# Will this change to a Trainium2 kernel pass its check?

The kernel runs 3 model parts in a row (qformer, siglip, santa) on the 8 cores of one Trainium2 chip. It is written with Tile and Bass and kept as a source tree under src/, which a build step joins into one file. The check builds it, runs it in the instruction-level simulator with the race detector on, and compares the outputs with a reference. The source before the change passes.

## The change

~~~diff
--- a/src/common/exchange.py
+++ b/src/common/exchange.py
@@ -23,6 +23,15 @@
                 self.cc.remote_dma(dst, src, remote_sem=self.slots[name], **route)
             total = len(sends) * engines(route)
         self.cc.wait_inc(self.slots[name], total, acquire=list(self.posts[name]))
+    def share(self, name, own, slots):
+        for arm in self.kit.tc.SwitchCoreId([mybir.EngineType.Pool], n=NODE):
+            total = 0
+            for away in (1, 2, 3):
+                other = lambda by: arm.logical // CORES * CORES + (arm.logical % CORES + by) % CORES
+                route = self.route(arm.logical, other(2 * away))
+                self.cc.remote_dma(slots(4 - away), own, remote_sem=self.slots[name], **route)
+                total += engines(self.route(other(2 * away), arm.logical))
+        self.cc.wait_inc(self.slots[name], total, acquire=list(self.posts[name]))
     def to_first(self, name, sends):
         slot = self.slots[name]
         for arm in self.kit.tc.SwitchCoreId([mybir.EngineType.Pool], n=NODE):
--- a/src/common/mesh.py
+++ b/src/common/mesh.py
@@ -5,7 +5,7 @@
     **{f"qformer_w_{n}": (None, QUAD) for n in ("q", "k", "v", "cq", "ck", "cv", "up")},
     **{f"qformer_b_{n}": (QUAD,) for n in ("q", "k", "v", "cq", "ck", "cv", "up")},
     "qformer_w_down": (QUAD, None),
-    "qformer_mem": ("hbm", None),
+    "qformer_mem": (EIGHTH, None),
     **{f"siglip_w_{n}": (None, EIGHTH) for n in ("q", "k", "v")},
     **{f"siglip_b_{n}": (EIGHTH,) for n in ("q", "k", "v")},
     "siglip_w_up": (None, QUAD),
--- a/src/qformer/layer.py
+++ b/src/qformer/layer.py
@@ -11,30 +11,32 @@
         warm(s, 9, 7)
         turned = selfattn.turn(s, plan)
         scores, v_0, v_1 = selfattn.project(s, plan, turned)
-        evacs = [source.turn(s, plan, 0, 2, "act")]
         exps, v_1 = selfattn.soften(s, plan, scores, v_1)
+        pieces, out = ((range(8), 2, "act"), (range(8, 11), 3, "dve")), []
         def fill(h):
+            if h < 2:
+                out.append(source.turn(s, plan, *pieces[h]))
             if h == 0:
-                evacs.append(source.turn_rest(s, plan, 0, 3, "dve"))
-            if h == 2:
-                evacs.append(source.turn(s, plan, 1, 7, "dve"))
-        marks, _, mixed = selfattn.mix(s, plan, exps, (v_0, v_1), fill)
-        out = [evac() for evac in evacs]
-        later = [
-            source.turn(s, plan, 2, 4, "act"),
-            source.turn(s, plan, 3, 0, "dve"),
-            source.turn_rest(s, plan, 2, 5, "act"),
-        ]
-        out += [evac() for evac in later]
-        for mark, bank in zip(out, (2, 3, 7, 4, 0, 5)):
-            s.banks([mark], bank)
+                out[0] = out[0]()
+        p_turned = selfattn.turn_p(s, plan, exps, fill)
+        out[1] = out[1]()
+        s.keep(out, plan.memT, plan.mem)
+        s.banks(out[:1], 2)
+        s.banks(out[1:], 3)
+        s.banks(p_turned, 4, 0, 5, 7)
+        s.keep([v_0, v_1], plan.v)
+        s.keep(p_turned, plan.pT)
+        s.rest(plan.xs, plan.x, plan.xqT, plan.xsT, plan.w_q, plan.w_k, plan.w_v, plan.q_a, plan.q_b, plan.k_a, plan.k_b)
+        s.rest(plan.p, plan.b_q, plan.b_k, *plan.soft.tensors, consts.eye, consts.zeros)
+        s.banks([v_1], 1)
+        s.banks(exps, 6)
+    wires.share("rows", plan.memT[:, 0, :, :], lambda slot: plan.memT[:, slot, :, :])
+    with section(kit, "self_mix") as s:
+        marks, mixed = selfattn.mix(s, plan)
         s.keep(mixed, plan.mix1)
         s.banks([mixed[0]], 6)
         s.banks([mixed[1]], 1)
-        s.keep([marks[2]], plan.xs, plan.x, plan.xqT, plan.xsT, plan.w_q, plan.w_k, plan.w_v)
-        s.keep([marks[2]], plan.q_a, plan.q_b, plan.k_a, plan.k_b)
-        s.keep([marks[2]], plan.v, plan.p, plan.pT, plan.b_q, plan.b_k, plan.b_v)
-        s.rest(*plan.mem, plan.memT, *plan.soft.tensors, consts.eye, consts.zeros)
+        s.rest(plan.v, plan.pT, plan.b_v)
     wires.post("mix1", [gather(plan.all1[:, :, :], plan.mix1[:, :], ROWS)])
 def source_keys(kit, plan, wires, stream):
     with section(kit, "source_keys") as s:
--- a/src/qformer/loads.py
+++ b/src/qformer/loads.py
@@ -11,8 +11,7 @@
     mem = ins["qformer_mem"]
     yield "x", plan.xs, [(plan.xs[:, :, :], ins["qformer_x"].rearrange("(i p) n -> p i n", p=128))]
     yield from (load(by_blocks, name) for name in ("w_k", "w_q", "w_v"))
-    for i, rows in enumerate(plan.mem):
-        yield f"mem{i}", rows, [(rows[:, :], mem[i * 128 : (i + 1) * 128, :])]
+    yield "mem", plan.mem, [(plan.mem[:, :], mem)]
     yield load(by_blocks, "w_ck")
     yield "w_o", plan.w_o, mix_rows(plan.w_o, ins["qformer_w_o"])
     yield load(by_blocks, "w_cv")
--- a/src/qformer/plan.py
+++ b/src/qformer/plan.py
@@ -28,8 +28,8 @@
             setattr(self, name, tensor)
         wide = {"cp": bf(128, c.HEADS, c.SOURCE), "cpT": bf(128, c.HEADS * 8, c.HALF)}
         self.cp, self.cpT = lay("act", wide, at=3 * c.DIM * 2).values()
-        self.mem = [kit.place(f"mem{i}", "a0", 2 * c.SOURCE_DIM * i, [128, c.SOURCE_DIM]) for i in range(4)]
-        after = {"memT": bf(128, c.SOURCE_TILES, c.OWN), "w_2": bf(128, c.SOURCE_TILES, 128), "v_2": bf(128, c.OWN)}
+        self.mem = kit.place("mem", "a0", 0, [128, c.SOURCE_DIM])
+        after = {"memT": bf(128, 4, c.SOURCE_TILES, 128), "w_2": bf(128, c.SOURCE_TILES, 128), "v_2": bf(128, c.OWN)}
         self.memT, self.w_2, self.v_2 = lay("a1", after).values()
         self.w_ck, self.w_cv, self.w_o, self.w_co = lay(
             "a2",
@@ -81,6 +81,7 @@
             setattr(self, name, tensor)
     def posts(self):
         return {
+            "rows": [self.memT[:, 1:4, :, :]],
             "keys a": [self.ck_a[:, 1, :]],
             "keys b": [self.ck_b[:, 1, :]],
             "values": [self.cv[:, 4:8, :]],
--- a/src/qformer/selfattn.py
+++ b/src/qformer/selfattn.py
@@ -53,9 +53,9 @@
     exps = [expo(s, soft, h, p[:, h, :], scores[h][0], [tops[h]]) for h in range(3)]
     v_out = copy(s, "act", plan.v[:, 1, :], v_1[0], [v_1[1]])
     return exps, v_out
-def mix(s, plan, exps, v_marks, fill):
+def turn_p(s, plan, exps, fill):
     kit, soft, p = s.kit, plan.soft, plan.p
-    banks, engines, turned = (4, 0, 5), ("dve", "dve", "act"), []
+    banks, turned = (4, 0, 5), []
     for h in range(3):
         done = inverse(s, soft, slice(h, h + 1), [exps[h]])
         shared = share(s, "dve", soft, h, p[:, h, :], [done])
@@ -63,12 +63,14 @@
         moves = [(tiles[:, kt * 128 : (kt + 1) * 128], p[:, h, kt * 128 : (kt + 1) * 128]) for kt in range(2)]
         flipped = flips(s, moves, [shared])
         fill(h)
-        turned.append((engines[h], plan.pT[:, 2 * h : 2 * h + 2, :].rearrange("p k n -> p (k n)"), tiles, [flipped]))
+        turned.append(("dve", plan.pT[:, 2 * h : 2 * h + 2, :].rearrange("p k n -> p (k n)"), tiles, [flipped]))
         if h:
             turned[h - 1] = copy(s, *turned[h - 1])
     turned[2] = copy(s, *turned[2])
-    marks = [mix_head(s, MIX, plan.v, plan.pT, 2, h, [turned[h], *v_marks]) for h in range(3)]
-    return marks, turned, finish_mix(s, MIX, marks, plan.b_v, plan.mix1)
+    return turned
+def mix(s, plan):
+    marks = [mix_head(s, MIX, plan.v, plan.pT, 2, h, ()) for h in range(3)]
+    return marks, finish_mix(s, MIX, marks, plan.b_v, plan.mix1)
 MIX = (6, 1)
 def mix_head(s, banks, v, p_turned, tiles, h, after):
     low, high = slice(0, 64), slice(64, 128)
--- a/src/qformer/source.py
+++ b/src/qformer/source.py
@@ -2,18 +2,15 @@
 from src.qformer import config as c
 K = c.SOURCE_TILES
 LOW, HIGH = slice(0, 64), slice(64, 128)
-def turn(s, plan, m, bank, engine, after=()):
-    spots = s.kit.bf16(bank).rearrange("p (k n) -> p k n", k=8)
-    flipped = flips(s, [(spots[:, k, :], plan.mem[m][:, k::K]) for k in range(8)], after)
-    return lambda: copy(s, engine, plan.memT[:, 0:8, m * 128 : (m + 1) * 128], spots, [flipped])
-def turn_rest(s, plan, m, bank, engine, after=()):
-    spots = s.kit.bf16(bank)[:, : 6 * 128].rearrange("p (k n) -> p k n", k=3)
-    moves = [(spots[:, k, i * 128 : (i + 1) * 128], plan.mem[m + i][:, 8 + k :: K]) for i in range(2) for k in range(3)]
-    flipped = flips(s, moves, after)
-    return lambda: copy(s, engine, plan.memT[:, 8:11, m * 128 : (m + 2) * 128], spots, [flipped])
+def turn(s, plan, tiles, bank, engine):
+    spots = s.kit.bf16(bank)[:, : 128 * len(tiles)].rearrange("p (k n) -> p k n", n=128)
+    flipped = flips(s, [(spots[:, i, :], plan.mem[:, k::K]) for i, k in enumerate(tiles)])
+    return lambda: copy(s, engine, plan.memT[:, 0, tiles[0] : tiles[-1] + 1, :], spots, [flipped])
+def blocks(out):
+    return out.rearrange("p (m n) -> p m n", m=4)
 def keys(s, plan, bank):
     out = s.kit.f32(bank)
-    done = chain(s, out, [(plan.w_ck[:, t, 0:128], plan.memT[:, t, :]) for t in range(K)])
+    done = chain(s, blocks(out), [(plan.w_ck[:, t, 0:128], plan.memT[:, :, t, :]) for t in range(K)])
     return add_col(s, "dve", plan.ck_a[:, 0, :], out, plan.b_ck[:, 0:1], [done])
 def pair_weights(s, plan):
     pool = s.kit.pool
@@ -21,7 +18,7 @@
     return s.op("pool", (), pool.tensor_copy, plan.w_2[:, :, 64:128], plan.w_cv[:, :, 128:192])
 def third_head(s, plan, bank, paired):
     out = s.kit.f32(bank)
-    done = chain(s, out, [(plan.w_2[:, t, :], plan.memT[:, t, :]) for t in range(K)], [paired])
+    done = chain(s, blocks(out), [(plan.w_2[:, t, :], plan.memT[:, :, t, :]) for t in range(K)], [paired])
     k_out = lambda: add_col(s, "act", plan.ck_b[:, 0, :], out[LOW, :], plan.b_ck[LOW, 1:2], [done])
     return lambda: (k_out(), copy(s, "dve", plan.v_2[HIGH, :], out[HIGH, :], [done]))
 def turn_back(s, plan, bank):
@@ -31,8 +28,8 @@
 def values(s, plan, m, bank, engine):
     out = s.kit.f32(bank)
     for i in range(2):
-        at = slice((m + i) * 128, (m + i + 1) * 128)
-        done = chain(s, out[:, i * 128 : (i + 1) * 128], [(plan.memT[:, t, at], plan.w_cv[:, t, 0:128]) for t in range(K)])
+        pairs = [(plan.memT[:, m + i, t, :], plan.w_cv[:, t, 0:128]) for t in range(K)]
+        done = chain(s, out[:, i * 128 : (i + 1) * 128], pairs)
     spots = out[:, 0:256].rearrange("p (i n) -> p i n", i=2)
     return lambda: copy(s, engine, plan.cv[:, m : m + 2, 0:128], spots, [done])
 def swap(plan, name):
~~~

## Review

The diff adds share() to src/common/exchange.py: each core sends its own turned piece to three others and then calls wait_inc on slot "rows". This look is to find out how route, engines, slots, posts and the existing send helpers work there, and how the waits acquire the posted tiles.

~~~text
$ cat -n src/common/exchange.py | sed -n '1,75p'
1	from concourse import mybir
2	from concourse.libnrt import PhysicalAddress, get_dma_mask_from_physical, logical_to_physical_core_id
3	from src.common.mesh import CORES
4	GROUP = [list(range(CORES))]
5	NODE = 128
6	class Exchange:
7	    def __init__(self, kit, posts):
8	        self.kit, self.posts = kit, posts
9	        shared = [ap for aps in posts.values() for ap in aps]
10	        self.context = kit.tc.collective(replica_groups=GROUP, shared_outs=shared, sems=len(posts))
11	        self.cc = self.context.__enter__()
12	        self.slots = dict(zip(posts, self.cc.sems, strict=True))
13	    def post(self, name, sends):
14	        total = 0
15	        for kind, dst, src, pattern, sizes in sends:
16	            form = {kind: pattern, "sizes": sizes}
17	            total += self.cc.remote_dma_broadcast_einops(dst, src, remote_sem=self.slots[name], **form)
18	        self.cc.wait_inc(self.slots[name], total, acquire=list(self.posts[name]))
19	    def swap(self, name, sends):
20	        for arm in self.kit.tc.SwitchCoreId([mybir.EngineType.Pool], n=NODE):
21	            route = self.route(arm.logical, arm.logical ^ 1)
22	            for dst, src in sends:
23	                self.cc.remote_dma(dst, src, remote_sem=self.slots[name], **route)
24	            total = len(sends) * engines(route)
25	        self.cc.wait_inc(self.slots[name], total, acquire=list(self.posts[name]))
26	    def to_first(self, name, sends):
27	        slot = self.slots[name]
28	        for arm in self.kit.tc.SwitchCoreId([mybir.EngineType.Pool], n=NODE):
29	            rank = arm.logical % CORES
30	            for dst, src in sends(rank):
31	                self.cc.remote_dma(dst, src, remote_sem=slot, **self.route(arm.logical, arm.logical - rank))
32	            if rank == 0:
33	                total = sum(len(sends(r)) * engines(self.route(r, 0)) for r in range(CORES))
34	                self.cc.wait_inc(slot, total, acquire=list(self.posts[name]))
35	    @staticmethod
36	    def route(here, there):
37	        source, target = logical_to_physical_core_id(here), logical_to_physical_core_id(there)
38	        address = PhysicalAddress.from_phys(target)
39	        mask = get_dma_mask_from_physical(source, target)
40	        return {"pid": address.pnc, "routing_id": address.rid, "dma_engine_mask": mask}
41	    def close(self):
42	        self.context.__exit__(None, None, None)
43	def engines(route):
44	    return bin(route["dma_engine_mask"]).count("1")
45	def gather(dst, src, pattern, **sizes):
46	    return "repeat", dst, src, pattern, sizes
47	def scatter(dst, src, pattern, **sizes):
48	    return "rearrange", dst, src, pattern, sizes
~~~

exchange.py showed that remote_dma writes the peer's tile with a slot per post name, and that wait_inc acquires the posted tiles; the file itself writes out no wait for a receiver to be ready. share() sends core r+2s into slot s. This look asks how mesh.py defines EIGHTH and the axis "hbm", so whether same-parity cores hold the old 512 rows.

~~~text
$ cat -n src/common/mesh.py | sed -n '1,60p'
1	QUAD = ("core_a", "core_b")
2	EIGHTH = ("core_a", "core_b", "hbm")
3	CORES = 8
4	SHARDS = {
5	    **{f"qformer_w_{n}": (None, QUAD) for n in ("q", "k", "v", "cq", "ck", "cv", "up")},
6	    **{f"qformer_b_{n}": (QUAD,) for n in ("q", "k", "v", "cq", "ck", "cv", "up")},
7	    "qformer_w_down": (QUAD, None),
8	    "qformer_mem": ("hbm", None),
9	    **{f"siglip_w_{n}": (None, EIGHTH) for n in ("q", "k", "v")},
10	    **{f"siglip_b_{n}": (EIGHTH,) for n in ("q", "k", "v")},
11	    "siglip_w_up": (None, QUAD),
12	    "siglip_b_up": (QUAD,),
13	    "siglip_w_down": (QUAD, None),
14	    **{f"santa_w_{n}": (None, EIGHTH) for n in ("q", "k", "v", "o")},
15	    **{f"santa_b_{n}": (EIGHTH,) for n in ("q", "k", "v", "o")},
16	    "santa_k_past": (EIGHTH, None, None, None),
17	    "santa_v_past": (EIGHTH, None, None, None),
18	}
~~~

The diff changes plan.mem to one tile in "a0" and memT to a [128, 4, SOURCE_TILES, 128] tile in "a1" that peers now write remotely. This look asks, from src/qformer/plan.py, what else is laid over "a0" and "a1", and at which offsets.

~~~text
$ cat -n src/qformer/plan.py | sed -n '1,80p'
1	from src.common.arena import BF16, F32
2	from src.common.norm import Stats
3	from src.common.softmax import Soft
4	from src.qformer import config as c
5	class Plan:
6	    def __init__(self, kit):
7	        bf = lambda *shape: (list(shape), BF16)
8	        lay = kit.line_up
9	        for name, tensor in lay(
10	            "act",
11	            {
12	                "xs": bf(128, 2, c.DIM),
13	                "x": bf(128, c.DIM),
14	                "xqT": bf(128, c.TILES, c.HALF),
15	                "w_q": bf(128, c.TILES, c.COLS),
16	                "w_k": bf(128, c.TILES, c.COLS),
17	                "w_v": bf(128, c.TILES, c.COLS),
18	                "xsT": bf(128, c.TILES, c.POSITIONS),
19	                "q_a": bf(128, c.HALF),
20	                "q_b": bf(64, c.HALF),
21	                "k_a": bf(128, c.POSITIONS),
22	                "k_b": bf(64, c.POSITIONS),
23	                "v": bf(128, 2, c.COLS),
24	                "p": bf(128, c.HEADS, c.POSITIONS),
25	                "pT": bf(128, c.HEADS * 2, c.HALF),
26	            },
27	        ).items():
28	            setattr(self, name, tensor)
29	        wide = {"cp": bf(128, c.HEADS, c.SOURCE), "cpT": bf(128, c.HEADS * 8, c.HALF)}
30	        self.cp, self.cpT = lay("act", wide, at=3 * c.DIM * 2).values()
31	        self.mem = [kit.place(f"mem{i}", "a0", 2 * c.SOURCE_DIM * i, [128, c.SOURCE_DIM]) for i in range(4)]
32	        after = {"memT": bf(128, c.SOURCE_TILES, c.OWN), "w_2": bf(128, c.SOURCE_TILES, 128), "v_2": bf(128, c.OWN)}
33	        self.memT, self.w_2, self.v_2 = lay("a1", after).values()
34	        self.w_ck, self.w_cv, self.w_o, self.w_co = lay(
35	            "a2",
36	            {
37	                "w_ck": bf(128, c.SOURCE_TILES, c.COLS),
38	                "w_cv": bf(128, c.SOURCE_TILES, c.COLS),
39	                "w_o": bf(128, c.TILES, c.DIM),
40	                "w_co": bf(128, c.TILES, c.DIM),
41	            },
42	        ).values()
43	        self.w_up, self.w_down = lay("a3", {"w_up": bf(128, c.TILES, c.HIDDEN), "w_down": bf(128, c.TILES, c.DIM)}).values()
44	        self.ck_a, self.ck_b, self.cv = lay(
45	            "kv", {"ck_a": bf(128, 2, c.OWN), "ck_b": bf(64, 2, c.OWN), "cv": bf(128, 8, c.COLS)}
46	        ).values()
47	        self.w_cq, self.mixT, self.xn, self.x1T, self.x2T, self.hid, self.cq_a, self.cq_b = lay(
48	            "row",
49	            {
50	                "w_cq": bf(128, c.TILES, c.COLS),
51	                "mixT": bf(128, c.TILES, c.HALF),
52	                "xn": bf(128, c.DIM),
53	                "x1T": bf(128, c.TILES, c.HALF),
54	                "x2T": bf(128, c.TILES, c.HALF),
55	                "hid": bf(128, c.TILES, c.HALF),
56	                "cq_a": bf(128, c.HALF),
57	                "cq_b": bf(64, c.HALF),
58	            },
59	        ).values()
60	        self.rows, self.wide = lay("act", {"rows0": ([32, c.DIM], F32), "wide0": bf(32, c.NEXT)}, at=12288).values()
61	        self.wire(kit)
62	        self.vectors(kit)
63	    def wire(self, kit):
64	        bf = lambda *shape: (list(shape), BF16)
65	        placed = kit.line_up(
66	            "wire",
67	            {
68	                "mix1": bf(128, c.COLS),
69	                "all1": bf(128, 8, c.COLS),
70	                "mix2": bf(128, c.COLS),
71	                "all2": bf(128, 8, c.COLS),
72	                "part": bf(128, c.DIM),
73	                "parts": bf(128, c.DIM),
74	                "xn0T": bf(128, 32 * c.NEXT // 128),
75	                "all_xn0T": bf(128, 8, 32 * c.NEXT // 128),
76	                "y0": bf(32, c.DIM),
77	                "all_y0": bf(128, 2, c.DIM),
78	            },
79	        )
80	        for name, tensor in placed.items():
~~~

mesh.py maps hbm as the last of EIGHTH; plan.py puts memT at the start of "a1", w_2 and v_2 after it, mem at "a0" offset 0. Still open: whether other stages live in "a0" or "a1" and early remote writes. This look asks how layer.py orders sections and whom the keep, banks and rest calls name.

~~~text
$ cat -n src/qformer/layer.py | sed -n '1,78p'
1	from src.common.exchange import gather, scatter
2	from src.common.matmul import preload, warm
3	from src.common.order import section
4	from src.qformer import close, cross, fold, mlp, selfattn, source
5	from src.siglip import config as after
6	ROWS = "R p n -> S p R n"
7	FIRST = (6, 1)
8	def self_attention(kit, plan, wires):
9	    consts = kit.consts
10	    with section(kit, "self_attention") as s:
11	        warm(s, 9, 7)
12	        turned = selfattn.turn(s, plan)
13	        scores, v_0, v_1 = selfattn.project(s, plan, turned)
14	        evacs = [source.turn(s, plan, 0, 2, "act")]
15	        exps, v_1 = selfattn.soften(s, plan, scores, v_1)
16	        def fill(h):
17	            if h == 0:
18	                evacs.append(source.turn_rest(s, plan, 0, 3, "dve"))
19	            if h == 2:
20	                evacs.append(source.turn(s, plan, 1, 7, "dve"))
21	        marks, _, mixed = selfattn.mix(s, plan, exps, (v_0, v_1), fill)
22	        out = [evac() for evac in evacs]
23	        later = [
24	            source.turn(s, plan, 2, 4, "act"),
25	            source.turn(s, plan, 3, 0, "dve"),
26	            source.turn_rest(s, plan, 2, 5, "act"),
27	        ]
28	        out += [evac() for evac in later]
29	        for mark, bank in zip(out, (2, 3, 7, 4, 0, 5)):
30	            s.banks([mark], bank)
31	        s.keep(mixed, plan.mix1)
32	        s.banks([mixed[0]], 6)
33	        s.banks([mixed[1]], 1)
34	        s.keep([marks[2]], plan.xs, plan.x, plan.xqT, plan.xsT, plan.w_q, plan.w_k, plan.w_v)
35	        s.keep([marks[2]], plan.q_a, plan.q_b, plan.k_a, plan.k_b)
36	        s.keep([marks[2]], plan.v, plan.p, plan.pT, plan.b_q, plan.b_k, plan.b_v)
37	        s.rest(*plan.mem, plan.memT, *plan.soft.tensors, consts.eye, consts.zeros)
38	    wires.post("mix1", [gather(plan.all1[:, :, :], plan.mix1[:, :], ROWS)])
39	def source_keys(kit, plan, wires, stream):
40	    with section(kit, "source_keys") as s:
41	        started = close.residual(s, FIRST, plan.b_o, plan.x)
42	        a = source.keys(s, plan, 2)
43	        s.op("pool", (), kit.pool.tensor_copy, plan.norm_a[:, :, :], plan.norm_a16[:, :, :])
44	        gate = s.gate(a)
45	        s.keep([a], plan.ck_a)
46	        s.banks([a], 2)
47	        s.keep([started], plan.x, plan.b_o, kit.consts.eye, kit.consts.ones)
48	        s.banks([started], *FIRST)
49	        s.rest(plan.memT, plan.w_ck, plan.b_ck, plan.norm_a, plan.norm_a16)
50	    stream.batch("vec1", gate)
51	    wires.swap("keys a", source.swap(plan, "keys a"))
52	def first_close(kit, plan, wires, stream):
53	    with section(kit, "first_pick") as s:
54	        picked = close.pick(s, plan, plan.all1)
55	        s.keep(picked, plan.mixT)
56	        s.rest(plan.all1)
57	    with section(kit, "first_close") as s:
58	        paired = source.pair_weights(s, plan)
59	        projected = close.project(s, plan, FIRST, plan.mixT, plan.w_o)
60	        gate = s.gate(projected[1])
61	        evac = []
62	        fill = lambda: evac.append(source.third_head(s, plan, 4, paired))
63	        normed = close.norm(s, plan, FIRST, (0, 3), projected, plan.x1T, plan.norm_a, fill)
64	        out = evac[0]()
65	        s.keep(out[:1], plan.ck_b)
66	        s.keep(out[1:], plan.v_2)
67	        s.banks(out, 4)
68	        s.keep([normed[2], normed[5]], plan.x1T)
69	        s.banks([normed[2]], 0)
70	        s.banks([normed[5]], 3)
71	        s.banks([normed[2], normed[5]], *FIRST)
72	        s.rest(plan.mixT, plan.xn, plan.w_o, plan.w_ck, plan.w_cv, plan.w_2, plan.memT, plan.b_ck)
73	        s.rest(plan.norm_a, *plan.stats.tensors, kit.consts.eye, kit.consts.power)
74	    stream.batch("vec2", gate)
75	    wires.swap("keys b", source.swap(plan, "keys b"))
76	SCORES = (4, 5, 6, 7, 0, 1)
77	CROSS_MIX = (5, 6)
78	def cross_start(kit, plan, wires):
~~~

layer.py showed the old section covering the attention, its mix and all turns of mem, then wires.post("mix1") on the exchange; source_keys reads memT. The new code splits the section and exchanges between. This look asks what section, keep, banks and rest in src/common/order.py, imported on line 3, wait for and release.

~~~text
$ cat -n src/common/order.py | sed -n '1,80p'
1	from contextlib import contextmanager
2	ENGINES = ("pe", "act", "dve", "pool")
3	RING = 8
4	VECTORS = 5
5	class Lines:
6	    def __init__(self, tc):
7	        names = [*ENGINES, *(f"load{k}" for k in range(RING)), *(f"vec{k}" for k in range(VECTORS))]
8	        self.semaphores = {name: tc.alloc_semaphore(name) for name in names}
9	        self.gate, self.opened = tc.alloc_semaphore("gate"), 0
10	def whole(tensor):
11	    return tensor[tuple(slice(None) for _ in tensor.shape)]
12	class Section:
13	    def __init__(self, kit, lines, done):
14	        self.kit, self.lines, self.done = kit, lines, done
15	        self.count, self.reached = {}, {}
16	        self.engines = {"pe": kit.pe, "act": kit.act, "dve": kit.dve, "pool": kit.pool, "sp": kit.sp}
17	    def mark(self, line, ins, by=1):
18	        ins.then_inc(self.lines[line], by)
19	        self.count[line] = self.count.get(line, 0) + by
20	        return line, self.count[line]
21	    def wait(self, engine, *marks):
22	        for mark in marks:
23	            line, n = mark
24	            if self.reached.get((engine, line), 0) < n:
25	                self.engines[engine].wait_ge(self.lines[line], n)
26	                self.reached[engine, line] = n
27	    def op(self, engine, after, call, *args, **kwargs):
28	        self.wait(engine, *after)
29	        return self.mark(engine, call(*args, **kwargs))
30	    def gate(self, *marks):
31	        self.wait("pool", *marks)
32	        lines = self.kit.lines
33	        self.kit.pool.nop().then_inc(lines.gate, 1)
34	        lines.opened += 1
35	        return lines.opened
36	    def keep(self, marks, *tensors):
37	        for line, n in marks:
38	            self.done.setdefault((self.lines[line], n), []).extend(whole(t) for t in tensors)
39	    def rest(self, *tensors):
40	        self.keep([*self.count.items()], *tensors)
41	    def banks(self, marks, *numbers):
42	        self.keep(marks, *(self.kit.arena.banks[k] for k in numbers))
43	@contextmanager
44	def section(kit, name):
45	    done = {}
46	    with kit.tc.tile_critical(name=name, done=done):
47	        s = Section(kit, kit.lines.semaphores, done)
48	        yield s
49	        s.rest()
~~~

order.py showed marks per engine line, and done maps a semaphore count to tensors released then. Open hazards: early remote writes into "a1", bytes of "a0" that mem1 to mem3 held, key order by slot, pool order. This look asks who else places in "a0" or "a1", who calls self_attention, and where Exchange is made.

~~~text
$ grep -rnE '"a0"|"a1"|self_attention|source_keys|Exchange\(|\.posts\(|norm_a16|"hbm"|qformer_mem' src
src/schedule.py:34:        wires = Exchange(kit, one.posts())
src/schedule.py:37:        qformer.self_attention(kit, one, wires)
src/schedule.py:38:        qformer.source_keys(kit, one, wires, stream)
src/schedule.py:45:        wires = Exchange(kit, two.posts(one))
src/schedule.py:52:        wires = Exchange(kit, three.posts(two))
src/common/mesh.py:2:EIGHTH = ("core_a", "core_b", "hbm")
src/common/mesh.py:8:    "qformer_mem": ("hbm", None),
src/common/arena.py:7:    "a0": 22528,
src/common/arena.py:8:    "a1": 22528,
src/qformer/layer.py:8:def self_attention(kit, plan, wires):
src/qformer/layer.py:10:    with section(kit, "self_attention") as s:
src/qformer/layer.py:39:def source_keys(kit, plan, wires, stream):
src/qformer/layer.py:40:    with section(kit, "source_keys") as s:
src/qformer/layer.py:43:        s.op("pool", (), kit.pool.tensor_copy, plan.norm_a[:, :, :], plan.norm_a16[:, :, :])
src/qformer/layer.py:49:        s.rest(plan.memT, plan.w_ck, plan.b_ck, plan.norm_a, plan.norm_a16)
src/qformer/plan.py:31:        self.mem = [kit.place(f"mem{i}", "a0", 2 * c.SOURCE_DIM * i, [128, c.SOURCE_DIM]) for i in range(4)]
src/qformer/plan.py:33:        self.memT, self.w_2, self.v_2 = lay("a1", after).values()
src/qformer/plan.py:96:        items |= dict.fromkeys(("norm_a16", "norm_c16"), ([128, 2, c.TILES], BF16))
src/qformer/loads.py:7:    return [*heads("b_k", (0,)), *heads("b_q", (0,))], heads("b_v"), [*heads("b_ck"), b_o, *columns(ins, plan.norm_a16, "a")]
src/qformer/loads.py:11:    mem = ins["qformer_mem"]
src/siglip/layer.py:10:        columns = s.op("pool", (), kit.pool.tensor_copy, plan.norm_a[:, :, :], plan.norm_a16[:, :, :])
src/siglip/layer.py:26:        s.rest(plan.norm_a, plan.norm_a16, plan.pack.cols, *plan.soft.tensors)
src/siglip/plan.py:13:            **lay("a1", {"s_w_up": bf(128, c.TILES, c.HIDDEN)}),
src/siglip/plan.py:14:            **lay("a0", {"s_w_down": bf(128, c.HIDDEN_TILES, c.DIM)}),
src/siglip/plan.py:38:        vectors |= {"s_norm_a16": bf(128, 2, c.TILES), "s_norm_a": ([128, 2, c.TILES], F32)}
src/siglip/plan.py:39:        self.b_o, self.b_down, self.norm_a16, self.norm_a = lay("vec", vectors, at).values()
src/siglip/loads.py:24:        yield column(plan.norm_a16, plan.norm_a16[:, i, :], ins["siglip_" + name])
~~~

The grep showed "a0" and "a1" reused only by siglip's s_w_down and s_w_up, each 22528 bytes in arena.py, and three Exchange constructions in src/schedule.py with self_attention called on line 37. This look asks what precedes and follows each Exchange, whether it is closed, and when the siglip plan is placed.

~~~text
$ cat -n src/schedule.py | sed -n '1,66p'
1	from concourse import mybir
2	from concourse.bass import ds
3	from src.common.arena import Arena
4	from src.common.consts import Consts
5	from src.common.exchange import Exchange
6	from src.common.kit import Kit
7	from src.common.matmul import preload
8	from src.common.order import section
9	from src.common.stream import Stream, small
10	from src.qformer import layer as qformer
11	from src.qformer.loads import early_vectors
12	from src.qformer.loads import late_vectors as qformer_vectors
13	from src.qformer.loads import source as qformer_source
14	from src.qformer.plan import Plan as QformerPlan
15	from src.santa import layer as santa
16	from src.santa.loads import late_vectors as santa_vectors
17	from src.santa.loads import source as santa_source
18	from src.santa.plan import Plan as SantaPlan
19	from src.santa.plan import constants as santa_constants
20	from src.siglip import layer as siglip
21	from src.siglip.loads import late_vectors as siglip_vectors
22	from src.siglip.loads import source as siglip_source
23	from src.siglip.plan import Plan as SiglipPlan
24	def run(tc, ins, outs):
25	    with tc.nc.sbuf_tensor("slab", [128, Arena.total()], mybir.dt.uint8):
26	        kit = Kit(tc, ins, outs, tc.nc.sbuf_base - Arena.total())
27	        kit.consts = Consts(kit)
28	        one = QformerPlan(kit)
29	        two = SiglipPlan(kit, one.end)
30	        three = SantaPlan(kit, two.end)
31	        loads = [*qformer_source(kit, one), *siglip_source(kit, two), *santa_source(kit, three)]
32	        vectors = [*qformer_vectors(kit, one, two.pack), *siglip_vectors(kit, two), *santa_vectors(kit, three)]
33	        stream = Stream(kit, between(loads, vectors, "w_co"))
34	        wires = Exchange(kit, one.posts())
35	        start(kit, one, two, three)
36	        stream.batch("w_o")
37	        qformer.self_attention(kit, one, wires)
38	        qformer.source_keys(kit, one, wires, stream)
39	        qformer.first_close(kit, one, wires, stream)
40	        qformer.cross_start(kit, one, wires)
41	        qformer.cross_attention(kit, one, wires, stream)
42	        qformer.feed_forward(kit, one, wires, stream, two.pack)
43	        qformer.hand_over(kit, one, wires, stream)
44	        wires.close()
45	        wires = Exchange(kit, two.posts(one))
46	        qformer.rows_out(kit, one, wires)
47	        siglip.attend(kit, two, wires, stream, one.all_xn0T)
48	        siglip.feed_forward(kit, two, wires, stream, one.all_y0)
49	        qformer.output(kit, one)
50	        siglip.hand_over(kit, two, wires, stream, three)
51	        wires.close()
52	        wires = Exchange(kit, three.posts(two))
53	        siglip.rows_out(kit, two, wires)
54	        santa.columns(kit, three, wires, two.all_xn3T)
55	        santa.attend(kit, three, wires)
56	        siglip.output(kit, two)
57	        santa.finish(kit, three, wires, two.x2_cols)
58	        wires.close()
59	        santa.output(kit, three)
60	def between(loads, vectors, name):
61	    at = [load[0] for load in loads].index(name) + 1
62	    return [*loads[:at], ("vec2", None, vectors), *loads[at:]]
63	def start(kit, one, two, three):
64	    with section(kit, "start") as s:
65	        zeros = kit.consts.fill(s)
66	        kit.read_half("dve")
~~~

schedule.py showed that Exchange opens on line 34 before start and closes on line 44, while loads of siglip share one stream. So memT now is in shared_outs until line 44, and s_w_up lies over it. This look asks where lib/concourse defines collective, shared_outs and wait_inc.

~~~text
$ grep -rnE 'shared_outs|def collective\(|def wait_inc|def remote_dma\(|class .*Collective' lib/concourse
(library or docs, not printed)
~~~

The grep pointed to lib/concourse/tile.py: class TileCollectiveContext at line 603, its shared_outs field at line 692 and wait_inc at line 727. This look asks what entering and leaving the collective does to a tensor in shared_outs.

~~~text
$ cat -n lib/concourse/tile.py | sed -n '603,680p'
(library or docs, not printed)
~~~

Lines 603 to 680 showed that the ready signal and transfers keep Pool program order, that a ready signal waits, among other things, for arrivals already announced on its ring slots unless these were settled, and that sends use slots. The new "rows" post adds a slot. This look asks how lines 681 to 760 treat shared_outs, wait_inc and slot reuse.

~~~text
$ cat -n lib/concourse/tile.py | sed -n '681,760p'
(library or docs, not printed)
~~~

Lines 727 to 760 showed that acquired buffers are guarded for this core's later accesses and that, where arms of a core switch announce different totals, a dependent past the join is held to the greatest of them. Lines 681 to 760 did not show slot reuse. This look asks where the ring of collective semaphores is sized and where the DMA mask that share() counts through engines() is computed.

~~~text
$ grep -rnE 'def get_dma_mask_from_physical|def logical_to_physical_core_id|COLLECTIVE[A-Z_]*SEM[A-Z_]* *[:=]|[A-Z_]*SEM[A-Z_]*COLLECTIVE[A-Z_]* *[:=]|_collective_sem[a-z_]*(:.*)? = |ring of collective|collective (semaphore )?ring|num_collective_sem|n_collective_sem|collective_ring' lib/concourse
(library or docs, not printed)
~~~

The grep pointed to libnrt.py line 702 for the mask, to tile_slot_turns.py line 1 for a refusal of a ring slot on which two holders within a single TileContext count, and gave no ring size. One slot more shifts those of the collectives at schedule.py lines 45 and 52. This look asks when lines 1 to 80 refuse such sharing.

~~~text
$ cat -n lib/concourse/tile_slot_turns.py | sed -n '1,80p'
(library or docs, not printed)
~~~

Lines 1 to 80 of tile_slot_turns.py showed that the file refuses a slot on which two holders within a single TileContext count, but not the full rule or the ring size. Still open: DMA mask counts by arm, bank 7, other references to the old mem names. The question for the run is whether any of these fires.

## Verdict

1. The change loads 128 memory rows per core instead of 512, turns them into memT slot 0, sends that slot to the three same-parity cores, and splits self_attention in two sections.
2. Values: share() puts core r+2s (mod 8) in slot s. Same-parity cores hold four blocks and the swap with logical ^ 1 (exchange.py:21) likely brings the other four. Keys and values use the same slot order, so the rotation likely cancels in attention.
3. Early remote writes: memT opens "a1" (plan.py:33). The grep showed siglip's s_w_up there as well. The Exchange opens before start (schedule.py:34), and its ready signal and transfers keep Pool order (tile.py:603-622). Remote slots 1:4 and local slot 0 are disjoint.
4. Read before arrival: formerly local evacuations ordered the reads. Now wait_inc names memT[:, 1:4] in acquire=, so what a core reads from or writes to those slots afterwards is held until the announced arrivals are in (tile.py:739-741). Own slot 0 is kept under the marks in out.
5. Count: total is taken from the last arm, and the wait follows the join. Equal mask counts across arms are likely by symmetry; libnrt.py:702 was not read, so this stays open and weighs most.
6. Ring slots: each Exchange closes before the next opens (schedule.py:44-52). Slot sharing likely stays ordered, but the ring size was not read.
7. Bank 7 and mem-name references were not closed. No failure was found on the lines read.

Forecast: passes.

## The check

~~~text
tile_stack_qformer_siglip_santa.py: 39 modules, 1792 lines
Relative error of output 0 in the simulator: 4.842e-03
Relative error of output 1 in the simulator: 5.893e-03
Relative error of output 2 in the simulator: 6.633e-03
1 passed
~~~

## What the pass rests on

The run passed with errors of 4.842e-03 to 6.633e-03, so bank 7, the mask counts and the mem names did not fire, without showing why. The count and acquire in share() now guard reads of slots 1 to 3. This look asks where SemaphoreRace and RaceCondition are defined in lib/concourse, as a lowered count would likely surface there.

~~~text
$ grep -rnE 'SemaphoreRace|class RaceCondition|raise RaceCondition|semaphore race' lib/concourse
(library or docs, not printed)
~~~

share() counts the arrivals of three senders and acquires the posted tile. This look asks where memT is named across src/ after the change, to learn what reads the received slots.

~~~text
$ grep -rnE 'memT|total \+?= |"rows"' src
src/common/exchange.py:14:        total = 0
src/common/exchange.py:17:            total += self.cc.remote_dma_broadcast_einops(dst, src, remote_sem=self.slots[name], **form)
src/common/exchange.py:24:            total = len(sends) * engines(route)
src/common/exchange.py:28:            total = 0
src/common/exchange.py:33:                total += engines(self.route(other(2 * away), arm.logical))
src/common/exchange.py:42:                total = sum(len(sends(r)) * engines(self.route(r, 0)) for r in range(CORES))
src/qformer/cross.py:43:    total = s.op("dve", exps, kit.dve.tensor_tensor, col(2), col(0), col(1), kit.ALU.add)
src/qformer/layer.py:23:        s.keep(out, plan.memT, plan.mem)
src/qformer/layer.py:33:    wires.share("rows", plan.memT[:, 0, :, :], lambda slot: plan.memT[:, slot, :, :])
src/qformer/layer.py:51:        s.rest(plan.memT, plan.w_ck, plan.b_ck, plan.norm_a, plan.norm_a16)
src/qformer/layer.py:74:        s.rest(plan.mixT, plan.xn, plan.w_o, plan.w_ck, plan.w_cv, plan.w_2, plan.memT, plan.b_ck)
src/qformer/layer.py:99:        s.rest(plan.x1T, plan.w_cq, plan.b_cq, plan.ck_a, plan.v_2, plan.w_cv, plan.memT, kit.consts.eye)
src/qformer/source.py:8:    return lambda: copy(s, engine, plan.memT[:, 0, tiles[0] : tiles[-1] + 1, :], spots, [flipped])
src/qformer/source.py:13:    done = chain(s, blocks(out), [(plan.w_ck[:, t, 0:128], plan.memT[:, :, t, :]) for t in range(K)])
src/qformer/source.py:21:    done = chain(s, blocks(out), [(plan.w_2[:, t, :], plan.memT[:, :, t, :]) for t in range(K)], [paired])
src/qformer/source.py:31:        pairs = [(plan.memT[:, m + i, t, :], plan.w_cv[:, t, 0:128]) for t in range(K)]
src/qformer/plan.py:32:        after = {"memT": bf(128, 4, c.SOURCE_TILES, 128), "w_2": bf(128, c.SOURCE_TILES, 128), "v_2": bf(128, c.OWN)}
src/qformer/plan.py:33:        self.memT, self.w_2, self.v_2 = lay("a1", after).values()
src/qformer/plan.py:84:            "rows": [self.memT[:, 1:4, :, :]],
~~~

The greps pointed to race_detector.pyi lines 41 and 42, where SemaphoreRace is a kind of RaceCondition, and to source.py lines 13, 21 and 31 as readers of memT slots. This look asks whether race_detector.pyi says when a wait that any of three senders can satisfy is reported.

~~~text
$ cat -n lib/concourse/race_detector.pyi | sed -n '1,70p'
(library or docs, not printed)
~~~

Lines 1 to 70 of race_detector.pyi named the reports but did not show when a wait that any of three senders can satisfy is reported. In share(), line 33 of exchange.py adds the engines of three routes. The question for the run is how the check ends when just the last of these is counted.

Line 33 of exchange.py sums the arrivals of all three senders into the count of slot "rows". With the last route alone counted, the wait is met once any subset of the increments reaches that number, so nothing proves that slots 1 to 3 of memT have landed when source.keys reads them (source.py:13). Different senders' increments can then meet the wait, which the race detector likely reports as a semaphore race, ahead of any report on the bytes themselves.

~~~diff
--- a/src/common/exchange.py
+++ b/src/common/exchange.py
@@ -30,7 +30,7 @@
                 other = lambda by: arm.logical // CORES * CORES + (arm.logical % CORES + by) % CORES
                 route = self.route(arm.logical, other(2 * away))
                 self.cc.remote_dma(slots(4 - away), own, remote_sem=self.slots[name], **route)
-                total += engines(self.route(other(2 * away), arm.logical))
+                total = engines(self.route(other(2 * away), arm.logical))
         self.cc.wait_inc(self.slots[name], total, acquire=list(self.posts[name]))
     def to_first(self, name, sends):
         slot = self.slots[name]
~~~

The build likely succeeds and the run likely ends in SemaphoreRace, on a wait for the semaphore of slot "rows" ahead of the reads of memT in source_keys.

~~~text
tile_stack_qformer_siglip_santa.py: 39 modules, 1792 lines
E   concourse.bass_interp.WorkerFailure: Worker process crashed during simulation: 1 (exit code 1), 5 (exit code 1)
E   Worker 1 raised RuntimeError: Attempt to read data for sbuf tensor timed_kernel/memT_121 (id: 34) accessed memory that's partially uninitialized [len(self.mem_ids) = 158]
E   caused by RuntimeError: in instruction I-890: OpDebugInfo(OpDebugInfoData { op_name: None, tensorizer_id: None, filename: Some("tile_stack_qformer_siglip_santa.py"), lineno: Some(263), bass_funcname: Some("common_matmul__chain"), kernel_name: Some("test_tile_stack_qformer_siglip_santa:timed_kernel"), 
E   (The other workers' errors are in this exception's `raised`, and on stderr.)
1 failed
~~~

## Why

In share() of src/common/exchange.py, line 33 adds the engines of three incoming routes into the count for slot "rows", and wait_inc announces that count with memT[:, 1:4] in acquire=. With the full count the check passed. With only that line changed, so that just the last route counted, worker 1 raised a partially uninitialized read of memT_121 in common_matmul__chain. This isolates the count; the runs do not isolate the acquire list, the section split or the entry barrier.

The verdict was right; the forecast for the break slipped in naming SemaphoreRace, since the printed error came from the uninitialized-read check, not the race detector.

In these runs, reads of tiles written by peers held where the announced count covered all the sends into them, and failed where it covered one route of three.

Read before the verdict: src/common/exchange.py:1-75, src/common/mesh.py:1-60, src/qformer/plan.py:1-80, src/qformer/layer.py:1-78, src/common/order.py:1-80, src/schedule.py:1-66, lib/concourse/tile.py:603-680, lib/concourse/tile.py:681-760, lib/concourse/tile_slot_turns.py:1-80.
